# Will this change to a Trainium2 kernel pass its check?

The kernel runs 3 model parts in a row (fastc, vitl, phimoe) on the 8 cores of one Trainium2 chip. It is written with Tile and Bass and kept as a source tree under src/, which a build step joins into one file. The check builds it, runs it in the instruction-level simulator with the race detector on, and compares the outputs with a reference. The source before the change passes.

## The change

~~~diff
--- a/src/common/attend.py
+++ b/src/common/attend.py
@@ -84,13 +84,10 @@
         lag = {"fill": 0, "neg": 1, "put": 1, "pv": 3, "back": 4}
         steps = [(what, t - lag[what] + ((what, g) in s.early), g) for t in range(-1, tiles + 4) for what, g in s.order]
         steps = [step for step in steps if 0 <= step[1] < tiles]
-        idle = {("fill", 0): 6, ("fill", 1): 4, ("fill", 2): 3}
+        idle = {("fill", 0): 2, ("fill", 1): 2, ("fill", 2): 1}
         for what, j, g in steps:
             if what == "neg" and ("fill", j) in idle:
                 warm(idle["fill", j], out[:])
-            if what in ("pv", "back") and j >= tiles - 2:
-                f.red.wait(nc.tensor, fills * tiles)
-                warm(2, rows[0][:])
             {"fill": lambda: fill(j, g), "neg": lambda: turn(j, "neg"), "put": lambda: put(j, g), "pv": lambda: pv(j), "back": lambda: turn(j, "back")}[what]()
         order = [spec for group in s.fills for spec in group]
         for j in range(tiles + 3):
--- /dev/null
+++ b/src/common/late.py
@@ -0,0 +1,10 @@
+class Late:
+    def __init__(self, rows, make):
+        self.rows, self.make, self.tile = rows, make, None
+    def __call__(self):
+        if self.tile is None:
+            self.tile = self.make()
+        return self.tile
+def ready(tile):
+    return Late(tile.shape[0], lambda: tile)
+
--- a/src/common/norm.py
+++ b/src/common/norm.py
@@ -37,7 +37,8 @@
                 c = i * half + k
                 engine = nc.vector if i and func is Act.Identity else nc.scalar
                 affine(kit, engine, h[:, c, cols], turned[i][:, k, cols], gain(c), bias(c), func)
-    for t, x in enumerate(tiles):
+    for t, tile in enumerate(tiles):
+        x = tile()
         z = zone.tile(f"{name}_z{t}", [x.shape[0], chunks * 128], BF)
         normalize(kit, zone, x, z[:], eps, f"{name}{t}", nc.scalar if t else None)
         if t < len(hooks):
--- a/src/fastc/attn.py
+++ b/src/fastc/attn.py
@@ -2,6 +2,7 @@
 from src.common.attend import Shape, attend
 from src.common.base import BF, F32, P, Alu
 from src.common.exchange import scatter
+from src.common.late import Late
 from src.common.project import down
 from src.common.warm import warm
 from src.fastc import config as C
@@ -40,10 +41,9 @@
     down(kit, groups, lambda c, part: window[:, c, part], lambda c: wo[:, c, :], 8, env.rows["o"][:])
     env.stream.done("o")
     env.stream.refill()
-    news = []
-    for t, (x, y) in enumerate(zip(tiles, (y0, y1))):
-        new = keep.tile(f"fo_x{t}", x.shape, F32)
-        nc.vector.tensor_tensor(out=new[:], in0=y[:], in1=x[:], op=Alu.add)
-        news.append(new)
-    return news
+    def new_x(t, y):
+        new = keep.tile(f"fo_x{t}", y.shape, F32)
+        nc.vector.tensor_tensor(out=new[:], in0=y[:], in1=tiles[t]()[:], op=Alu.add)
+        return new
+    return [Late(y.shape[0], lambda t=t, y=y: new_x(t, y)) for t, y in enumerate((y0, y1))]
 
--- a/src/fastc/conv.py
+++ b/src/fastc/conv.py
@@ -1,4 +1,5 @@
 from src.common.base import BF, F32, P, Act, Alu
+from src.common.late import Late
 from src.common.norm import normed
 from src.common.project import down
 from src.fastc import config as C
@@ -7,7 +8,7 @@
 def gate(kit, env, tiles, zone):
     nc, cols = kit.nc, env.cols
     u = zone.tile("u", [P, C.KC, C.WIN], BF)
-    h = normed(kit, zone, NORM, [x[:] for x in tiles], C.WINDOW, C.WIN, C.KC, lambda c: cols("g_c", c), lambda c: cols("b_c", c), C.EPS, "gate", early=True, idle=((0, 7), (14, 7)))
+    h = normed(kit, zone, NORM, [lambda t=t: t()[:] for t in tiles], C.WINDOW, C.WIN, C.KC, lambda c: cols("g_c", c), lambda c: cols("b_c", c), C.EPS, "gate", early=True, idle=((0, 7), (7, 7)))
     w = env.stream.get("pw1")[:].rearrange("p (k n) -> p k n", k=4)
     for m in range(C.KC):
         both = kit.arena.bank(f"both{m}", [P, 2, C.WIN], F32, BOTH[m])
@@ -34,17 +35,16 @@
         for c in range(C.KC):
             for j in range(C.TAPS):
                 nc.tensor.matmul(out[:, c * P : (c + 1) * P], lhsT=u[:, c, first + j : first + j + n], rhs=env.diag[:, j * C.KC + c, :], start=j == 0, stop=j == C.TAPS - 1)
-        taps.append(out[:])
-    s = normed(kit, zone, NORM, taps, FROM_TAPS, 168, C.KC, lambda c: cols("g_dw", c), lambda c: cols("b_dw", c), C.EPS, "dw", func=Act.Silu, early=True, idle=((0, 7), (5, 7)))
+        taps.append(lambda out=out: out[:])
+    s = normed(kit, zone, NORM, taps, FROM_TAPS, 168, C.KC, lambda c: cols("g_dw", c), lambda c: cols("b_dw", c), C.EPS, "dw", func=Act.Silu, early=True, idle=((0, 7), (3, 7)))
     w = env.stream.get("vp")[:, 2048:4096].rearrange("p (k n) -> p k n", k=4)
     ys = [arena.bank(f"pw2_y{t}", [n, C.D], F32, OUT[t]) for t, n in enumerate((P, 40))]
     down(kit, [[(ys[0][:], C.ALL)], [(ys[1][:], slice(P, 168))]], lambda c, part: s[:, c, part], lambda c: w[:, c, :], C.KC, env.rows["pw2"][:])
     env.stream.done("vp")
     env.stream.refill()
-    news = []
-    for t, (x, y) in enumerate(zip(tiles, ys)):
+    def new_x(t, y):
         new = keep.tile(f"pw2_x{t}", y.shape, F32)
-        nc.vector.tensor_tensor(out=new[:], in0=y[:], in1=x[0 : y.shape[0], :], op=Alu.add)
-        news.append(new)
-    return news
+        nc.vector.tensor_tensor(out=new[:], in0=y[:], in1=tiles[t]()[0 : y.shape[0], :], op=Alu.add)
+        return new
+    return [Late(y.shape[0], lambda t=t, y=y: new_x(t, y)) for t, y in enumerate(ys)]
 
--- a/src/fastc/ffn.py
+++ b/src/fastc/ffn.py
@@ -1,11 +1,12 @@
 from src.common.base import BF, F32, Act, Alu
+from src.common.late import Late
 from src.common.norm import normed
 from src.common.project import down
 from src.fastc import config as C
 NORM, PRE, OUT = (0, 1), (2, 3, 4, 5), (6, 7)
-def ffn(kit, env, name, tiles, picks, width, parts, zone, keep, hooks=(), between=None):
+def ffn(kit, env, name, tiles, picks, width, parts, zone, keep, hooks=()):
     nc, cols, stream, arena = kit.nc, env.cols, env.stream, kit.arena
-    h = normed(kit, zone, NORM, [x[:] for x in tiles], picks, width, C.KC, lambda c: cols("g_" + name, c), lambda c: cols("b_" + name, c), C.EPS, name, early=True, idle=((0, 7), (12, 7)), hooks=hooks)
+    h = normed(kit, zone, NORM, [lambda t=t: t()[:] for t in tiles], picks, width, C.KC, lambda c: cols("g_" + name, c), lambda c: cols("b_" + name, c), C.EPS, name, early=True, idle=((0, 7), (6, 7)), hooks=hooks)
     hid = zone.tile(name + "_hid", [128, 16, width], BF)
     for m in range(16):
         up = stream.get(f"{name}u{m // 8}")[:].rearrange("p (k n) -> p k n", k=4)
@@ -18,12 +19,11 @@
     ys = [arena.bank(f"{name}_y{t}", [n, C.D], F32, OUT[t]) for t, n in enumerate(rows_of)]
     wd = [stream.get(f"{name}d{i}")[:].rearrange("p (k n) -> p k n", k=8) for i in range(2)]
     groups = [[(ys[t][rows, :], part) for rows, part in parts[t]] for t in range(2)]
-    down(kit, groups, lambda c, part: hid[:, c, part], lambda c: wd[c // 8][:, c % 8, :], 16, env.rows[name][:], between)
+    down(kit, groups, lambda c, part: hid[:, c, part], lambda c: wd[c // 8][:, c % 8, :], 16, env.rows[name][:])
     stream.done(name + "d0", name + "d1")
-    news = []
-    for t, (x, y) in enumerate(zip(tiles, ys)):
+    def new_x(t, y):
         new = keep.tile(f"{name}_x{t}", y.shape, F32)
-        nc.vector.scalar_tensor_tensor(out=new[:], in0=y[:], scalar=0.5, in1=x[0 : y.shape[0]], op0=Alu.mult, op1=Alu.add)
-        news.append(new)
-    return news
+        nc.vector.scalar_tensor_tensor(out=new[:], in0=y[:], scalar=0.5, in1=tiles[t]()[0 : y.shape[0]], op0=Alu.mult, op1=Alu.add)
+        return new
+    return [Late(y.shape[0], lambda t=t, y=y: new_x(t, y)) for t, y in enumerate(ys)]
 
--- a/src/fastc/layer.py
+++ b/src/fastc/layer.py
@@ -1,5 +1,6 @@
 from src.common.base import BF, F32, P, Alu, Env, row
 from src.common.consts import load_column, load_row, signed_swap
+from src.common.late import ready
 from src.common.rank0 import collect
 from src.common.warm import spread_row, warm
 from src.fastc import config as C
@@ -15,7 +16,7 @@
 def begin(kit, stream, const, temp, keep):
     env = Env()
     env.stream = stream
-    env.x = load_x(kit, temp)
+    env.x = [ready(x) for x in load_x(kit, temp)]
     env.first = first_columns(kit).load(const, temp, 0, kit.nc.scalar)
     env.rows = {"f1": load_row(kit, kit.arena.rows, "row_f1", kit.ins["fastc_b_f1down"], kit.nc.scalar)}
     start_qkv(kit, env, keep)
@@ -67,8 +68,8 @@
     x = conv(kit, env, x, arena.left.restart(), arena.keep.restart())
     x = ffn(kit, env, "f2", x, C.OWNED, C.OWN, OWN_PARTS, arena.right.restart(), arena.keep)
     env.stream.refill()
-    y0 = final(kit, env, 0, x[0], arena.left.restart(), arena.keep)
-    return y0, lambda: publish(kit, y0, final(kit, env, 1, x[1], arena.left, arena.keep))
+    y0 = final(kit, env, 0, x[0](), arena.left.restart(), arena.keep)
+    return y0, lambda: publish(kit, y0, final(kit, env, 1, x[1](), arena.left, arena.keep))
 def publish(kit, b, a):
     nc = kit.nc
     full = nc.dram_tensor("y0_full", [C.T, C.D], BF)
--- a/src/fastc/qkv.py
+++ b/src/fastc/qkv.py
@@ -50,7 +50,7 @@
     nc.vector.memset(env.ka[C.E : C.E + 1, :, :, :], 1.0)
 def qkv(kit, env, tiles, zone):
     nc, cols = kit.nc, env.cols
-    h = normed(kit, zone, NORM, [x[:] for x in tiles], C.OWNED, C.OWN, C.KC, lambda c: cols("g_a", c), lambda c: cols("b_a", c), C.EPS, "qkv", early=True, idle=((0, 7), (14, 7)))
+    h = normed(kit, zone, NORM, [lambda t=t: t()[:] for t in tiles], C.OWNED, C.OWN, C.KC, lambda c: cols("g_a", c), lambda c: cols("b_a", c), C.EPS, "qkv", early=True, idle=((0, 7), (7, 7)))
     qk, vb, va = zone.tile("s_qk", [P, C.HEADS, C.OWN], BF), zone.tile("s_vb", [P, C.HEADS, C.E], BF), zone.tile("s_va", [32, C.HEADS, C.E], BF)
     product, turn = rotated(kit, env, h, zone, qk)
     product(0)
--- a/src/phimoe/layer.py
+++ b/src/phimoe/layer.py
@@ -56,8 +56,8 @@
     return {
         0: [lambda: last.send(vit.h, x)],
         2: [attn.clear, end.clear],
-        7: [last.up],
-        9: [last.down],
+        8: [last.up],
+        10: [last.down],
         15: [last.total],
         16: [norm.center],
         17: [norm.scale],
--- a/src/vitl/mlp.py
+++ b/src/vitl/mlp.py
@@ -7,7 +7,7 @@
 LAG = 2
 def start(kit, env, x, zone):
     nc, cols = kit.nc, env.cols
-    env.h = normed(kit, zone, NORM, [x[:]], [[(ALL, ALL, ALL)]], P, C.KC, lambda c: cols("g_m", c), lambda c: cols("b_m", c), C.EPS, "vm", idle=((12, 7),))
+    env.h = normed(kit, zone, NORM, [lambda: x[:]], [[(ALL, ALL, ALL)]], P, C.KC, lambda c: cols("g_m", c), lambda c: cols("b_m", c), C.EPS, "vm", idle=((7, 7),))
     env.bias = zone.tile("vm_bias", [P, 32], F32)
     twice = cols.tile[:, cols.at["b_up"] : cols.at["b_up"] + 64]
     nc.gpsimd.tensor_scalar(out=env.bias[:], in0=twice[:, bass.ds(kit.pid * 4, 32)], scalar1=C.SLOPE, scalar2=None, op0=Alu.mult)
~~~

## Review

The diff turns tiles into callables inside normed, and moves residual adds to the first call. The question is which callers of normed, ffn, hooks and between exist in src, and whether each passes callables after the change.

~~~text
$ grep -rnE 'normed\(|ffn\(|between|hooks|env\.x\b|load_x|normalize\(' src
src/vitl/mlp.py:10:    env.h = normed(kit, zone, NORM, [x[:]], [[(ALL, ALL, ALL)]], P, C.KC, lambda c: cols("g_m", c), lambda c: cols("b_m", c), C.EPS, "vm", idle=((12, 7),))
src/vitl/qkv.py:11:    normalize(kit, zone, y0[:], z[:], C.EPS, "vn")
src/common/norm.py:5:def normalize(kit, zone, x, z, eps, name, engine=None):
src/common/norm.py:28:def normed(kit, zone, banks, tiles, picks, width, chunks, gain, bias, eps, name, func=Act.Identity, early=False, idle=(), hooks=()):
src/common/norm.py:42:        normalize(kit, zone, x, z[:], eps, f"{name}{t}", nc.scalar if t else None)
src/common/norm.py:43:        if t < len(hooks):
src/common/norm.py:44:            hooks[t]()
src/common/project.py:1:def down(kit, groups, lhs, rhs, chunks, bias=None, between=None):
src/common/project.py:4:        if i == 1 and between:
src/common/project.py:5:            between()
src/fastc/layer.py:10:from src.fastc.load import Rotation, diagonals, halo_mask, load_x
src/fastc/layer.py:18:    env.x = load_x(kit, temp)
src/fastc/layer.py:44:    hooks = (env.first.turn, lambda: interleave(kit, env, arena.right))
src/fastc/layer.py:47:    x = ffn(kit, env, "f1", env.x, C.WINDOW, C.WIN, PARTS, arena.left, arena.keep, hooks)
src/fastc/layer.py:68:    x = ffn(kit, env, "f2", x, C.OWNED, C.OWN, OWN_PARTS, arena.right.restart(), arena.keep)
src/fastc/final.py:7:    normalize(kit, zone, x[:], z[:], C.EPS, f"fin{t}")
src/fastc/conv.py:10:    h = normed(kit, zone, NORM, [x[:] for x in tiles], C.WINDOW, C.WIN, C.KC, lambda c: cols("g_c", c), lambda c: cols("b_c", c), C.EPS, "gate", early=True, idle=((0, 7), (14, 7)))
src/fastc/conv.py:38:    s = normed(kit, zone, NORM, taps, FROM_TAPS, 168, C.KC, lambda c: cols("g_dw", c), lambda c: cols("b_dw", c), C.EPS, "dw", func=Act.Silu, early=True, idle=((0, 7), (5, 7)))
src/fastc/ffn.py:6:def ffn(kit, env, name, tiles, picks, width, parts, zone, keep, hooks=(), between=None):
src/fastc/ffn.py:8:    h = normed(kit, zone, NORM, [x[:] for x in tiles], picks, width, C.KC, lambda c: cols("g_" + name, c), lambda c: cols("b_" + name, c), C.EPS, name, early=True, idle=((0, 7), (12, 7)), hooks=hooks)
src/fastc/ffn.py:21:    down(kit, groups, lambda c, part: hid[:, c, part], lambda c: wd[c // 8][:, c % 8, :], 16, env.rows[name][:], between)
src/fastc/load.py:4:def load_x(kit, zone):
src/fastc/qkv.py:53:    h = normed(kit, zone, NORM, [x[:] for x in tiles], C.OWNED, C.OWN, C.KC, lambda c: cols("g_a", c), lambda c: cols("b_a", c), C.EPS, "qkv", early=True, idle=((0, 7), (14, 7)))
~~~

The grep shows the normed calls in vitl/mlp.py:10, fastc/conv.py:10 and 38, ffn.py:8 and qkv.py:53, all rewritten by the diff. Where inside normed is the deferred add now emitted relative to zone tiles and engine work? This follows from the diff hunk in norm.py.

~~~text
$ cat -n src/common/norm.py | sed -n '1,52p'
1	from src.common.base import BF, F32, Act, Alu
2	from src.common.warm import warm
3	CHUNK = 512
4	BANK = 512
5	def normalize(kit, zone, x, z, eps, name, engine=None):
6	    nc = kit.nc
7	    n, d = x.shape
8	    parts = d // CHUNK
9	    stats = zone.tile(name + "_st", [n, parts * 6], F32)
10	    for c in range(parts):
11	        nc.vector.bn_stats(out=stats[:, c * 6 : c * 6 + 6], in_=x[:, c * CHUNK : (c + 1) * CHUNK])
12	    mv = zone.tile(name + "_mv", [n, 2], F32)
13	    nc.vector.bn_aggr(out=mv[:], in_=stats[:])
14	    rs = zone.tile(name + "_rs", [n, 1], F32)
15	    nc.vector.tensor_scalar(out=mv[:, 1:2], in0=mv[:, 1:2], scalar1=eps, scalar2=None, op0=Alu.add)
16	    nc.gpsimd.tensor_tensor(out=rs[:], in0=mv[:, 1:2], in1=kit.power[0:n, :], op=Alu.pow)
17	    if engine is nc.scalar:
18	        shift = zone.tile(name + "_nm", [n, 1], F32)
19	        nc.vector.tensor_scalar(out=shift[:], in0=mv[:, 0:1], scalar1=-1.0, scalar2=rs[:], op0=Alu.mult, op1=Alu.mult)
20	        nc.scalar.activation(out=z, in_=x, func=Act.Identity, scale=rs[:], bias=shift[:])
21	    else:
22	        (engine or nc.vector).tensor_scalar(out=z, in0=x, scalar1=mv[:, 0:1], scalar2=rs[:], op0=Alu.subtract, op1=Alu.mult)
23	def affine(kit, engine, out, in_, gain, bias, func=Act.Identity):
24	    if engine is kit.nc.scalar:
25	        engine.activation(out=out, in_=in_, func=func, scale=gain, bias=bias)
26	    else:
27	        engine.tensor_scalar(out=out, in0=in_, scalar1=gain, scalar2=bias, op0=Alu.mult, op1=Alu.add)
28	def normed(kit, zone, banks, tiles, picks, width, chunks, gain, bias, eps, name, func=Act.Identity, early=False, idle=(), hooks=()):
29	    nc = kit.nc
30	    half = chunks // 2
31	    turned = [kit.arena.bank(f"{name}_t{i}", [128, half, width], F32, b) for i, b in enumerate(banks)]
32	    assert half * width <= BANK
33	    h = zone.tile(name + "_h", [128, chunks, width], BF)
34	    def empty(cols):
35	        for k in range(half):
36	            for i in range(2):
37	                c = i * half + k
38	                engine = nc.vector if i and func is Act.Identity else nc.scalar
39	                affine(kit, engine, h[:, c, cols], turned[i][:, k, cols], gain(c), bias(c), func)
40	    for t, x in enumerate(tiles):
41	        z = zone.tile(f"{name}_z{t}", [x.shape[0], chunks * 128], BF)
42	        normalize(kit, zone, x, z[:], eps, f"{name}{t}", nc.scalar if t else None)
43	        if t < len(hooks):
44	            hooks[t]()
45	        if t < len(idle):
46	            warm(kit, *idle[t], f"{name}{t}")
47	        for c in range(chunks):
48	            for part, tokens, cols in picks[t]:
49	                nc.tensor.matmul(turned[c // half][:, c % half, cols], lhsT=z[part, c * 128 : (c + 1) * 128], rhs=kit.ident[part, tokens], start=True, stop=True)
50	        if early:
51	            empty(picks[t][0][2])
52	    if not early:
~~~

The same diff passes Late objects through the layer. Which arena does each stage restart, and when, compared with the first call of each Late tile? This follows from the hunks of fastc/layer.py.

~~~text
$ cat -n src/fastc/layer.py | sed -n '1,80p'
1	from src.common.base import BF, F32, P, Alu, Env, row
2	from src.common.consts import load_column, load_row, signed_swap
3	from src.common.rank0 import collect
4	from src.common.warm import spread_row, warm
5	from src.fastc import config as C
6	from src.fastc.attn import attention, start_mixed
7	from src.fastc.conv import conv
8	from src.fastc.ffn import ffn
9	from src.fastc.final import final
10	from src.fastc.load import Rotation, diagonals, halo_mask, load_x
11	from src.fastc.qkv import interleave, qkv, start_qkv
12	from src.fastc.weights import columns, first_columns
13	PARTS = [[(C.ALL, C.ALL)], [(slice(0, C.N1), slice(P, C.WIN))]]
14	OWN_PARTS = [[(C.ALL, C.ALL)], [(C.TO_A, slice(120, C.OWN))]]
15	def begin(kit, stream, const, temp, keep):
16	    env = Env()
17	    env.stream = stream
18	    env.x = load_x(kit, temp)
19	    env.first = first_columns(kit).load(const, temp, 0, kit.nc.scalar)
20	    env.rows = {"f1": load_row(kit, kit.arena.rows, "row_f1", kit.ins["fastc_b_f1down"], kit.nc.scalar)}
21	    start_qkv(kit, env, keep)
22	    env.swap = signed_swap(kit, const, 32, "swap32")
23	    env.mask = halo_mask(kit, const)
24	    return env
25	def prepare_columns(kit, env, const, temp):
26	    env.more = columns(kit).load(const, temp, 2, kit.nc.scalar)
27	def prepare_qkv(kit, env, const, temp):
28	    nc, ins = kit.nc, kit.ins
29	    env.rotation = Rotation(kit, const, temp, 3)
30	    env.row_qk = kit.arena.rows.tile("row_qk", [1, 2 * C.D], BF)
31	    both = env.row_qk[:].rearrange("p (h t e) -> p h t e", t=2, e=C.E)
32	    for t, name in enumerate("qk"):
33	        nc.gpsimd.dma_start(out=both[:, :, t, :], in_=row(ins["fastc_b_" + name]).rearrange("p (h e) -> p h e", e=C.E))
34	def prepare(kit, env, const, temp):
35	    nc, ins = kit.nc, kit.ins
36	    for key, name in (("f2", "b_f2down"), ("o", "b_o"), ("pw2", "b_pw2"), ("pw1", "b_pw1")):
37	        env.rows[key] = load_row(kit, kit.arena.rows, "row_" + key, ins["fastc_" + name], nc.gpsimd)
38	    env.rows["g_out"], env.rows["b_out"] = (load_row(kit, temp, "row_" + n, ins["fastc_" + n], nc.gpsimd) for n in ("g_out", "b_out"))
39	    env.bv = load_column(kit, const, "fbv", ins["fastc_b_v"], nc.gpsimd)
40	def run(kit, env, prepare_others, turn_others):
41	    arena = kit.arena
42	    prepare_columns(kit, env, arena.const, arena.right)
43	    prepare_qkv(kit, env, arena.const, arena.right)
44	    hooks = (env.first.turn, lambda: interleave(kit, env, arena.right))
45	    warm(kit, 30, 7, "start")
46	    env.cols = env.first
47	    x = ffn(kit, env, "f1", env.x, C.WINDOW, C.WIN, PARTS, arena.left, arena.keep, hooks)
48	    env.more.turn()
49	    env.rotation.turn()
50	    env.stream.done("qk")
51	    env.cols = env.more
52	    env.half_bias = arena.const.tile("half_bias", [P, C.KC], F32)
53	    at = env.cols.at["b_pw1"] + C.KC
54	    kit.nc.gpsimd.tensor_scalar(out=env.half_bias[:], in0=env.cols.tile[:, at : at + C.KC], scalar1=0.5, scalar2=None, op0=Alu.mult)
55	    qkv(kit, env, x, arena.left.restart())
56	    env.stream.refill(upto=18)
57	    prepare(kit, env, arena.const, arena.keep)
58	    env.diag = diagonals(kit, arena.right.restart(), env.cols)
59	    start_mixed(kit, env, arena.right)
60	    prepare_others()
61	    def meanwhile():
62	        for n, bank in (("g_out", 2), ("b_out", 3)):
63	            setattr(env, n, arena.rows.tile("f" + n, [P, C.D], BF))
64	            spread_row(kit, getattr(env, n)[:], env.rows[n], bank, n)
65	        turn_others()
66	    x = attention(kit, env, x, arena.left.restart(), arena.right, meanwhile)
67	    x = conv(kit, env, x, arena.left.restart(), arena.keep.restart())
68	    x = ffn(kit, env, "f2", x, C.OWNED, C.OWN, OWN_PARTS, arena.right.restart(), arena.keep)
69	    env.stream.refill()
70	    y0 = final(kit, env, 0, x[0], arena.left.restart(), arena.keep)
71	    return y0, lambda: publish(kit, y0, final(kit, env, 1, x[1], arena.left, arena.keep))
72	def publish(kit, b, a):
73	    nc = kit.nc
74	    full = nc.dram_tensor("y0_full", [C.T, C.D], BF)
75	    out = kit.outs[0]
76	    nc.gpsimd.dma_start(out=out[0:32, :], in_=a[C.A_ROWS, :])
77	    nc.gpsimd.dma_start(out=out[256 : 256 + P, :], in_=b[:])
78	    def store():
79	        for rows in (slice(32, 256), slice(256 + P, C.T)):
80	            nc.gpsimd.dma_start(out=out[rows, :], in_=full[rows, :])
~~~

norm.py:33 allocates the h tile before the loop in which tile() would run. In layer.py:67 and 68, restart() on keep and right is evaluated before conv and ffn, so it may precede deferred adds that read f1_x or fo_x. Where is restart defined?

~~~text
$ grep -rnE 'class |def (restart|tile|bank|release|__init__|clear)|restart\(|arena\.keep|\.bank\(' src
src/main.py:15:def tile_stack_fastc_vitl_phimoe_kernel(tc, ins, outs):
src/vitl/layer.py:21:    keep = arena.right.restart()
src/vitl/layer.py:22:    qkv(kit, env, y0, arena.left.restart(), keep)
src/vitl/layer.py:28:    x = attention(kit, env, y0, arena.left.restart(), keep, meanwhile)
src/vitl/layer.py:29:    start(kit, env, x, arena.left.restart())
src/vitl/layer.py:32:    mlp(kit, env, arena.left, arena.keep, steps, lambda y1, half: publish_y1(kit, full, y1, half))
src/vitl/mlp.py:20:    ys = [arena.bank(f"vm_y{s}", [P, 512], F32, OUT[s]) for s in range(2)]
src/vitl/mlp.py:32:                pre = arena.bank(f"vm_pre{m}", [P, P], F32, PRE[m % 3])
src/vitl/attn.py:31:        y = kit.arena.bank(f"vo_y{s}", [P, 512], F32, OUT[s])
src/vitl/qkv.py:13:    turned = kit.arena.bank("v_zt", [P, C.HALF, P], F32, NORM)
src/vitl/qkv.py:30:            out = arena.bank(f"{n}ps{m}", [P, P], F32, QK[i % 4])
src/vitl/qkv.py:42:        out = arena.bank(f"vps{s}", [P, 512], F32, V[s])
src/schedule.py:22:        env = fastc.begin(kit, stream, arena.const, arena.right, arena.keep)
src/common/norm.py:31:    turned = [kit.arena.bank(f"{name}_t{i}", [128, half, width], F32, b) for i, b in enumerate(banks)]
src/common/warm.py:3:    scratch = kit.arena.bank("warm_" + name, [P, 512], F32, bank)
src/common/warm.py:8:    ps = kit.arena.bank("spread_" + name, [P, n], F32, bank)
src/common/base.py:9:class Kit:
src/common/base.py:10:    def __init__(self, tc, ins, outs, arena):
src/common/base.py:14:class Env:
src/common/arena.py:7:class Zone:
src/common/arena.py:8:    def __init__(self, pool, name, start, size):
src/common/arena.py:10:    def tile(self, name, shape, dtype, at=None):
src/common/arena.py:20:    def restart(self, at=0):
src/common/arena.py:26:class Arena:
src/common/arena.py:27:    def __init__(self, sbuf, psum):
src/common/arena.py:34:    def bank(self, name, shape, dtype, bank):
src/common/arena.py:36:    def banks(self, name, shape, dtype, numbers):
src/common/arena.py:37:        return [self.bank(f"{name}{i}", shape, dtype, n) for i, n in enumerate(numbers)]
src/common/flow.py:1:class Flow:
src/common/flow.py:2:    def __init__(self, sem):
src/common/flow.py:12:class Flows:
src/common/flow.py:13:    def __init__(self, kit, prefix, names):
src/common/stream.py:5:class Load:
src/common/stream.py:6:    def __init__(self, key, *pieces):
src/common/stream.py:8:class Stream:
src/common/stream.py:9:    def __init__(self, kit, loads):
src/common/consts.py:34:class Columns:
src/common/consts.py:35:    def __init__(self, kit, name):
src/common/consts.py:59:        turned = kit.arena.bank(self.name + "_turned", [P, self.n], F32, self.bank)
src/common/attend.py:5:class Shape:
(101 lines in all)
~~~

restart is at arena.py:20. Does it only reset a cursor, and does the library then place a new tile over a live one by overlap, waiting on earlier accesses? This follows from layer.py:67-70 and the grep of restart.

~~~text
$ cat -n src/common/arena.py | sed -n '1,60p'
1	from src.common.base import F32, P
2	KB = 1024
3	SLOTS, SLOT_BYTES = 14, 8 * KB
4	PLAN = (("const", 13 * KB), ("rows", 11 * KB), ("ring", SLOTS * SLOT_BYTES), ("keep", 14 * KB), ("left", 19 * KB), ("right", 22 * KB))
5	BANK = 2 * KB
6	SIZE = {"dt.bfloat16": 2, "dt.float32": 4}
7	class Zone:
8	    def __init__(self, pool, name, start, size):
9	        self.pool, self.name, self.start, self.size, self.used, self.most = pool, name, start, size, 0, 0
10	    def tile(self, name, shape, dtype, at=None):
11	        width = SIZE[str(dtype)]
12	        for n in shape[1:]:
13	            width *= n
14	        at = self.used if at is None else at
15	        end = at + (width + 31) // 32 * 32
16	        assert end <= self.size, f"zone {self.name}: {name} ends at {end} of {self.size}"
17	        self.used = max(self.used, end)
18	        self.most = max(self.most, self.used)
19	        return self.pool.tile(list(shape), dtype, name=name, offset=self.start + at)
20	    def restart(self, at=0):
21	        self.used = at
22	        return self
23	    def part(self, start, size):
24	        assert start + size <= self.size
25	        return Zone(self.pool, f"{self.name}+{start}", self.start + start, size)
26	class Arena:
27	    def __init__(self, sbuf, psum):
28	        self.psum, self.zones, at = psum, {}, 0
29	        for name, size in PLAN:
30	            self.zones[name] = Zone(sbuf, name, at, size)
31	            at += size
32	    def __getattr__(self, name):
33	        return self.zones[name]
34	    def bank(self, name, shape, dtype, bank):
35	        return self.psum.tile(list(shape), dtype, name=name, offset=bank * BANK)
36	    def banks(self, name, shape, dtype, numbers):
37	        return [self.bank(f"{name}{i}", shape, dtype, n) for i, n in enumerate(numbers)]
~~~

Beside the cursor, the deferred adds of attention read tiles given by the layer. What order of tile placement does fastc attention have in its keep zone, and in which PSUM banks do y0 and y1 lie? This follows from the fastc/attn.py hunk.

~~~text
$ cat -n src/fastc/attn.py | sed -n '1,49p'
1	from concourse import bass
2	from src.common.attend import Shape, attend
3	from src.common.base import BF, F32, P, Alu
4	from src.common.exchange import scatter
5	from src.common.project import down
6	from src.common.warm import warm
7	from src.fastc import config as C
8	SHIFT = 4
9	OUT = (0, 1)
10	ORDER = [("fill", 1), ("neg", 0), ("pv", 0), ("fill", 2), ("put", 0), ("put", 1), ("fill", 0), ("back", 0), ("put", 2)]
11	def start_mixed(kit, env, keep):
12	    env.mixed = keep.tile("mixed", [C.E, C.T + 2 * SHIFT], BF)
13	    kit.nc.gpsimd.memset(env.mixed[:, 0:SHIFT], 0.0)
14	    kit.nc.gpsimd.memset(env.mixed[:, SHIFT + C.T :], 0.0)
15	def attention(kit, env, tiles, zone, keep, meanwhile):
16	    nc, q, k, v, mixed = kit.nc, env.q, env.k, env.v, env.mixed
17	    ka = env.ka[:].rearrange("p t r i -> p t (r i)")
18	    shape = Shape(
19	        name="fa", heads=[0], q_tiles=10, k_tiles=10, scale=0.125, order=ORDER, early=[("fill", 0)], warm=22, filler=0,
20	        fills=[[(0, 0, 512)], [(0, 512, 1024)], [(0, 1024, 1280)]], stacks=[[(0, range(0, 4))], [(0, range(4, 8))], [(0, range(8, 10))]],
21	        q=lambda h, j: q[:, j * P : (j + 1) * P], raw=lambda h, j: q[:, j * P : (j + 1) * P], keys=lambda h: k[:].rearrange("p r c -> p (r c)"),
22	        k=lambda h, i: k[:, i, 0:P] if i < 8 else ka[:, i - 8, :], value=lambda h, i: v[:, i, :], row=lambda j: q[C.E : C.E + 1, j * P : (j + 1) * P],
23	        values=lambda out: out[:, 0 : C.E].unsqueeze(1), sums=lambda out: out[:, C.E : C.E + 1], tiles=[q, k, env.ka, v, mixed, env.bv],
24	    )
25	    attend(kit, shape, zone, lambda j: mixed[:, SHIFT + j * P : SHIFT + (j + 1) * P], env.bv[:])
26	    window = keep.tile("window", [C.E, 8, C.WIN], BF)
27	    def windows(first, step, width):
28	        m = mixed[:, first : first + width]
29	        return bass.AP(m.tensor, m.offset, [list(m.ap[0]), [step, 8], [1, width]])
30	    scatter(kit, [(window[:, :, 0 : C.AL], "p R c", windows(SHIFT + 256, 128, C.AL), "p S c"),
31	                  (window[:, :, C.AL : C.BL], "p R c", windows(SHIFT - 4, 32, 40), "p S c"),
32	                  (window[:, :, C.BL :], "p R c", windows(SHIFT + 252, 128, 4), "p S c")])
33	    warm(kit, 4, 4, "fo")
34	    meanwhile()
35	    env.stream.arrival(window, window[0:1, 0, 0:1])
36	    env.stream.refill()
37	    wo = env.stream.get("o")[0 : C.E, :].rearrange("p (h n) -> p h n", h=8)
38	    y0, y1 = (kit.arena.bank(f"fo_y{t}", [n, C.D], F32, OUT[t]) for t, n in enumerate((P, C.N1)))
39	    groups = [[(y0[:], C.ALL)], [(y1[:], slice(P, C.WIN))]]
40	    down(kit, groups, lambda c, part: window[:, c, part], lambda c: wo[:, c, :], 8, env.rows["o"][:])
41	    env.stream.done("o")
42	    env.stream.refill()
43	    news = []
44	    for t, (x, y) in enumerate(zip(tiles, (y0, y1))):
45	        new = keep.tile(f"fo_x{t}", x.shape, F32)
46	        nc.vector.tensor_tensor(out=new[:], in0=y[:], in1=x[:], op=Alu.add)
47	        news.append(new)
48	    return news
~~~

The conv hunk moves the pw2_x adds past the end of conv. Which PSUM banks and zone tiles does conv use between its normed calls and its own last add? This follows from the fastc/conv.py hunk.

~~~text
$ cat -n src/fastc/conv.py | sed -n '1,50p'
1	from src.common.base import BF, F32, P, Act, Alu
2	from src.common.norm import normed
3	from src.common.project import down
4	from src.fastc import config as C
5	NORM, BOTH, TAPS, OUT = (2, 3), (4, 5, 6, 7), (0, 1), (4, 5)
6	FROM_TAPS = [[(C.ALL, C.ALL, C.ALL)], [(C.TO_A, C.TO_A, slice(P, 168))]]
7	def gate(kit, env, tiles, zone):
8	    nc, cols = kit.nc, env.cols
9	    u = zone.tile("u", [P, C.KC, C.WIN], BF)
10	    h = normed(kit, zone, NORM, [x[:] for x in tiles], C.WINDOW, C.WIN, C.KC, lambda c: cols("g_c", c), lambda c: cols("b_c", c), C.EPS, "gate", early=True, idle=((0, 7), (14, 7)))
11	    w = env.stream.get("pw1")[:].rearrange("p (k n) -> p k n", k=4)
12	    for m in range(C.KC):
13	        both = kit.arena.bank(f"both{m}", [P, 2, C.WIN], F32, BOTH[m])
14	        for s in (1, 0):
15	            at = s * C.D + m * P
16	            if s == 0:
17	                nc.tensor.matmul(both[:, 0, :], lhsT=env.rows["pw1"][:, at : at + P], rhs=kit.ones[0:1, 0 : C.WIN], start=True, stop=False)
18	            for k in range(C.KC):
19	                nc.tensor.matmul(both[:, s, :], lhsT=w[:, k, at : at + P], rhs=h[:, k, :], start=s == 1 and k == 0, stop=k == C.KC - 1)
20	        th = zone.tile(f"th{m}", [P, C.WIN], F32)
21	        nc.scalar.activation(out=th[:], in_=both[:, 1, :], func=Act.Tanh, scale=0.5, bias=env.half_bias[:, m : m + 1])
22	        for to, part in ((slice(C.CONV_B, C.WIN), slice(0, C.BL)), (slice(0, C.CONV_B), slice(C.BL, C.WIN))):
23	            nc.vector.scalar_tensor_tensor(out=u[:, m, to], in0=th[:, part], scalar=1.0, in1=both[:, 0, part], op0=Alu.add, op1=Alu.mult)
24	    env.stream.done("pw1")
25	    edge = u[:, :, C.CONV_BR : C.CONV_A]
26	    nc.vector.tensor_tensor(out=edge, in0=edge, in1=env.mask[:].unsqueeze(1).to_broadcast([P, C.KC, 8]), op=Alu.mult)
27	    return u
28	def conv(kit, env, tiles, zone, keep):
29	    nc, cols, arena = kit.nc, env.cols, kit.arena
30	    u = gate(kit, env, tiles, zone)
31	    taps = []
32	    for t, (first, n) in enumerate(((0, P), (C.CONV_A - 12, 40))):
33	        out = arena.bank(f"taps{t}", [n, C.D], F32, TAPS[t])
34	        for c in range(C.KC):
35	            for j in range(C.TAPS):
36	                nc.tensor.matmul(out[:, c * P : (c + 1) * P], lhsT=u[:, c, first + j : first + j + n], rhs=env.diag[:, j * C.KC + c, :], start=j == 0, stop=j == C.TAPS - 1)
37	        taps.append(out[:])
38	    s = normed(kit, zone, NORM, taps, FROM_TAPS, 168, C.KC, lambda c: cols("g_dw", c), lambda c: cols("b_dw", c), C.EPS, "dw", func=Act.Silu, early=True, idle=((0, 7), (5, 7)))
39	    w = env.stream.get("vp")[:, 2048:4096].rearrange("p (k n) -> p k n", k=4)
40	    ys = [arena.bank(f"pw2_y{t}", [n, C.D], F32, OUT[t]) for t, n in enumerate((P, 40))]
41	    down(kit, [[(ys[0][:], C.ALL)], [(ys[1][:], slice(P, 168))]], lambda c, part: s[:, c, part], lambda c: w[:, c, :], C.KC, env.rows["pw2"][:])
42	    env.stream.done("vp")
43	    env.stream.refill()
44	    news = []
45	    for t, (x, y) in enumerate(zip(tiles, ys)):
46	        new = keep.tile(f"pw2_x{t}", y.shape, F32)
47	        nc.vector.tensor_tensor(out=new[:], in0=y[:], in1=x[0 : y.shape[0], :], op=Alu.add)
48	        news.append(new)
49	    return news
~~~

Arena.py places tiles at fixed offsets with no ownership of its own. Hazards: ffn puts its y banks at 6 and 7 (diff context), idle warms use bank 7, and layer.py:71 defers x[1]() into a lambda. Does warm allocate bank 7 at count 0?

~~~text
$ cat -n src/common/warm.py | sed -n '1,20p'
1	from src.common.base import F32, P
2	def warm(kit, n, bank, name):
3	    scratch = kit.arena.bank("warm_" + name, [P, 512], F32, bank)
4	    for _ in range(n):
5	        kit.nc.tensor.matmul(scratch[:], lhsT=kit.ones[:, 0:P], rhs=kit.ones[:], start=True, stop=True)
6	def spread_row(kit, out, row, bank, name):
7	    n = row.shape[1]
8	    ps = kit.arena.bank("spread_" + name, [P, n], F32, bank)
9	    for c in range(0, n, 512):
10	        kit.nc.tensor.matmul(ps[:, c : c + 512], lhsT=kit.ones[0:1, 0:P], rhs=row[:, c : c + 512], start=True, stop=True)
11	    kit.nc.scalar.copy(out=out, in_=ps[:])
~~~

Beside the warm, bank numbers and the caller of the publish lambda decide whether f2_y1 outlives its bank. Which banks do final, vitl/qkv.py, Columns and Rotation name, and how is fastc.run's second result used?

~~~text
$ grep -rnE '^[A-Z0-9, ]+ = |fastc\.(run|begin)|publish|final\(|\bbank=|self\.bank|columns\(|Columns\(|\.load\(|vitl\.|vit\.|phimoe\.|interleave|first_columns|^def (run|start|qkv|normed)|y0\b' src
src/main.py:3:HEAD = ("core_a", "core_b")
src/vitl/config.py:1:T, D, FF, HEADS, E = 1024, 1024, 4096, 16, 64
src/vitl/config.py:2:KC = D // 128
src/vitl/config.py:3:HALF = 4
src/vitl/config.py:4:EPS = 1e-5
src/vitl/config.py:5:SLOPE = 1.702
src/vitl/layer.py:6:from src.vitl.attn import attention
src/vitl/layer.py:7:from src.vitl.mlp import mlp, start
src/vitl/layer.py:8:from src.vitl.qkv import qkv
src/vitl/layer.py:9:from src.vitl.weights import columns
src/vitl/layer.py:14:    env.cols = columns(kit).load(const, temp, 7, nc.gpsimd)
src/vitl/layer.py:19:def run(kit, env, y0, publish, meanwhile, beside):
src/vitl/layer.py:22:    qkv(kit, env, y0, arena.left.restart(), keep)
src/vitl/layer.py:25:    publish()
src/vitl/layer.py:28:    x = attention(kit, env, y0, arena.left.restart(), keep, meanwhile)
src/vitl/layer.py:32:    mlp(kit, env, arena.left, arena.keep, steps, lambda y1, half: publish_y1(kit, full, y1, half))
src/vitl/layer.py:33:def publish_y1(kit, full, y1, half):
src/vitl/mlp.py:5:NORM, PRE, OUT = (2, 3), (4, 5, 6), (0, 1)
src/vitl/mlp.py:6:ALL = slice(0, P)
src/vitl/mlp.py:7:LAG = 2
src/vitl/mlp.py:8:def start(kit, env, x, zone):
src/vitl/attn.py:7:OUT = (0, 1)
src/vitl/attn.py:8:ORDER = [("fill", 0), ("neg", 0), ("pv", 0), ("fill", 1), ("put", 0), ("back", 0), ("put", 1)]
src/vitl/attn.py:9:def attention(kit, env, y0, zone, keep, meanwhile):
src/vitl/attn.py:33:        nc.vector.tensor_tensor(out=x[:, s * 512 : (s + 1) * 512], in0=y[:], in1=y0[:], op=Alu.add)
src/vitl/weights.py:21:def columns(kit):
src/vitl/weights.py:22:    c = Columns(kit, "vcols")
src/vitl/qkv.py:6:NORM, QK, V = 0, (1, 2, 3, 4), (5, 6)
src/vitl/qkv.py:7:SLOT = 2 * C.E + 4
src/vitl/qkv.py:8:def hidden(kit, env, y0, zone):
src/vitl/qkv.py:11:    normalize(kit, zone, y0[:], z[:], C.EPS, "vn")
src/vitl/qkv.py:20:def qkv(kit, env, y0, zone, keep):
src/vitl/qkv.py:24:    h = hidden(kit, env, y0, zone)
src/schedule.py:8:from src.phimoe.weights import loads as phimoe_loads
src/schedule.py:10:from src.vitl.weights import loads as vitl_loads
src/schedule.py:11:TAIL = "vu0 vu1 vl0 vr0 kpast vu2 vu3 vl2 pq0 pq1 pkv vu4 vl4 vu5 vpast vu6 po0 vu7 vl6 po1 vr2 vr4 vr6"
src/schedule.py:16:def run(tc, ins, outs):
src/schedule.py:22:        env = fastc.begin(kit, stream, arena.const, arena.right, arena.keep)
src/schedule.py:26:            others.append(vitl.prepare(kit, stream, arena.const, arena.right))
src/schedule.py:27:            others.append(phimoe.prepare(kit, stream, arena.const, arena.right))
(143 lines in all)
~~~

The grep for restart listed lines 21, 22, 28, 29 and 32 of vitl/layer.py, which restarts right and left around qkv after fastc has returned. At what point are the stages of vitl run relative to the publish callable of fastc?

~~~text
$ cat -n src/vitl/layer.py | sed -n '1,50p'
1	from src.common.base import BF, POOL, SP, P, Env
2	from src.common.consts import load_column, load_row
3	from src.common.rank0 import collect
4	from src.common.warm import spread_row
5	from src.vitl import config as C
6	from src.vitl.attn import attention
7	from src.vitl.mlp import mlp, start
8	from src.vitl.qkv import qkv
9	from src.vitl.weights import columns
10	def prepare(kit, stream, const, temp):
11	    nc, ins = kit.nc, kit.ins
12	    env = Env()
13	    env.stream = stream
14	    env.cols = columns(kit).load(const, temp, 7, nc.gpsimd)
15	    env.row_o = load_row(kit, const, "v_row_o", ins["vitl_b_o"], nc.gpsimd)
16	    env.row_down = load_row(kit, const, "v_row_down", ins["vitl_b_down"], nc.gpsimd)
17	    env.bv = load_column(kit, const, "v_bv", ins["vitl_b_v"], nc.gpsimd)
18	    return env
19	def run(kit, env, y0, publish, meanwhile, beside):
20	    arena = kit.arena
21	    keep = arena.right.restart()
22	    qkv(kit, env, y0, arena.left.restart(), keep)
23	    env.stream.arrival(env.v, env.v[0:1, 0, 2:3])
24	    env.stream.refill(upto=32)
25	    publish()
26	    env.b_down = arena.rows.tile("v_b_down", [P, C.D], BF, at=8704)
27	    spread_row(kit, env.b_down[:], env.row_down, 6, "b_down")
28	    x = attention(kit, env, y0, arena.left.restart(), keep, meanwhile)
29	    start(kit, env, x, arena.left.restart())
30	    steps = beside(x)
31	    full = arena.ring.tile("y1_full", [P, 8, C.D], BF, at=8 * 1024)
32	    mlp(kit, env, arena.left, arena.keep, steps, lambda y1, half: publish_y1(kit, full, y1, half))
33	def publish_y1(kit, full, y1, half):
34	    nc, cols = kit.nc, slice(half * 512, (half + 1) * 512)
35	    rows = kit.outs[1][:, :].rearrange("(r p) c -> p r c", p=P)
36	    nc.sync.dma_start(out=rows[:, 0, cols], in_=y1[:, cols])
37	    store = lambda: nc.sync.dma_start(out=rows[:, 1:8, cols], in_=full[:, 1:8, cols])
38	    collect(kit, [(lambda r: full[:, r, cols], full[:, :, cols], y1[:, cols])], then=store, engines=(POOL, SP), stream=f"y1{half}")
~~~

warm.py:3 allocates scratch in its bank even at count 0, so warm_qkv0 is placed in bank 7 ahead of the f1_y1 add. In vitl/layer.py:22-25 qkv precedes publish, whose first act is x[1](). What uses bank 7 inside vitl qkv?

~~~text
$ cat -n src/vitl/qkv.py | sed -n '1,60p'
1	from src.common.base import BF, F32, P, Act, Alu
2	from src.common.exchange import scatter
3	from src.common.norm import affine, normalize
4	from src.common.warm import warm
5	from src.vitl import config as C
6	NORM, QK, V = 0, (1, 2, 3, 4), (5, 6)
7	SLOT = 2 * C.E + 4
8	def hidden(kit, env, y0, zone):
9	    nc, cols = kit.nc, env.cols
10	    z = zone.tile("v_z", [P, 512], BF)
11	    normalize(kit, zone, y0[:], z[:], C.EPS, "vn")
12	    warm(kit, 6, 7, "vn")
13	    turned = kit.arena.bank("v_zt", [P, C.HALF, P], F32, NORM)
14	    for c in range(C.HALF):
15	        nc.tensor.matmul(turned[:, c, :], lhsT=z[:, c * P : (c + 1) * P], rhs=kit.ident[:], start=True, stop=True)
16	    h = zone.tile("v_h", [P, C.KC, P], BF)
17	    for c in range(C.KC):
18	        affine(kit, nc.scalar if c < C.HALF else nc.vector, h[:, c, :], turned[:, c % C.HALF, :], cols("g_a", c), cols("b_a", c))
19	    return h
20	def qkv(kit, env, y0, zone, keep):
21	    nc, cols, stream, arena = kit.nc, env.cols, env.stream, kit.arena
22	    env.q, env.k, env.v = keep.tile("vq", [P, 8, P], BF), keep.tile("vk", [P, 8, P], BF), keep.tile("vv", [P, 8, SLOT], BF)
23	    nc.gpsimd.memset(env.v[:], 1.0)
24	    h = hidden(kit, env, y0, zone)
25	    sends, i = {}, 0
26	    for n in "qk":
27	        sends[n] = zone.tile("s_" + n, [P, 8, P], BF)
28	        for m in range(8):
29	            w = stream.get(f"v{n}{m // 4}")[:].rearrange("p (k n) -> p k n", k=8)
30	            out = arena.bank(f"{n}ps{m}", [P, P], F32, QK[i % 4])
31	            i += 1
32	            for c in range(C.KC):
33	                nc.tensor.matmul(out[:], lhsT=w[:, c, (m % 4) * P : (m % 4 + 1) * P], rhs=h[:, c, :], start=c == 0, stop=c == C.KC - 1)
34	            if m % 2:
35	                nc.vector.tensor_scalar(out=sends[n][:, m, :], in0=out[:], scalar1=cols("b_" + n, m), scalar2=None, op0=Alu.add)
36	            else:
37	                nc.scalar.activation(out=sends[n][:, m, :], in_=out[:], func=Act.Identity, bias=cols("b_" + n, m))
38	        stream.done(f"v{n}0", f"v{n}1")
39	    sends["v"] = zone.tile("s_v", [P, 8, P], BF)
40	    for s in range(2):
41	        w = stream.get(f"vv{s}")[:].rearrange("p (k n) -> p k n", k=8)
42	        out = arena.bank(f"vps{s}", [P, 512], F32, V[s])
43	        for c in range(C.KC):
44	            nc.tensor.matmul(out[:], lhsT=h[:, c, :], rhs=w[:, c, :], start=c == 0, stop=c == C.KC - 1)
45	        nc.scalar.copy(out=sends["v"][:, 4 * s : 4 * s + 4, :], in_=out[:].rearrange("p (a b) -> p a b", b=P))
46	    stream.done("vv0", "vv1")
47	    scatter(kit, [(env.q[:], "p R c", sends["q"][:], "p S c"), (env.k[:], "p R c", sends["k"][:], "p S c")],
48	            [(env.v[:, :, 2 : 2 + 2 * C.E], "p R c", sends["v"][:], "p S c")])
~~~

The last look was opened on vitl qkv and its answer stands beside this one. For either overlap the library decides: what does a pool do with a live tile when a later tile is placed at an overlapping offset, and with a later access to it?

~~~text
$ grep -rnE '[Oo]verlap|released|[Dd]eadlock|use.after|stale' docs
(library or docs, not printed)
~~~

The vitl lines show six real warm matmuls on bank 7 at qkv.py:12, before layer.py:25 calls publish. The docs grep pointed to a Tile page on compile-time deadlocks, unread, and did not answer the placement question. Does the check stop on this order?

## Verdict

1. The change defers each residual add to the first call of its Late tile, so the PSUM bank of y must last until then, where ffn, attention and conv used to emit the adds before returning.
2. Attention's adds: y lies in banks 0 and 1, while gate turns in 2 and 3 and warms 7. f1_x in keep is read inside gate, before conv places pw2_x there. Closed. Conv's adds: y lies in 4 and 5, and f2 turns in 0 and 1 first. The cursor restart moves no bytes (arena.py:20). The distance of fo_x from f2_h in right was not computed, so it stays open with low weight.
3. f1_y1 in bank 7: norm.py:46 allocates warm_qkv0 there before the second add, but at count 0 without a write (warm.py:3-5). Open, smaller.
4. f2_y1 in bank 7 weighs most. x[1]() sits in the publish lambda (layer.py:71). vitl/layer.py:22 runs qkv first, and vitl/qkv.py:12 issues six warm matmuls into bank 7. publish, with the f2_x1 add, follows at vitl/layer.py:25.
5. Likely, Tile makes the first warm write wait for the release of f2_y1, hence for the add. On the vector engine the add stands behind the vector affines of qkv.py:18, which need the matmuls of line 15, which stand behind the warm. That is a cycle. The release rule was not read, so a bad read remains the alternative.

Forecast: deadlock.

## The check

~~~text
tile_stack_fastc_vitl_phimoe.py: 38 modules, 1468 lines
E   concourse.bass_interp.DeadlockException: Deadlock detected!
E   Tile w26_2156 (needed by I-4904, InstRemoteWaitInc from src/common/stream.py:26) is waiting for a slot of tag 'offset=122880 bytes=8192 bufs=1 align_bytes=32' of pool 'sbuf' (bufs=1); all of that tag's slots are held by w12_636.
E   Tile w27_2162 (needed by I-4909, InstRemoteWaitInc from src/common/stream.py:26) is waiting for a slot of tag 'offset=131072 bytes=8192 bufs=1 align_bytes=32' of pool 'sbuf' (bufs=1); all of that tag's slots are held by w13_642.
E   Tile w32_3277 (needed by I-4974, InstRemoteWaitInc from src/common/stream.py:26) is waiting for a slot of tag 'offset=57344 bytes=8192 bufs=1 align_bytes=32' of pool 'sbuf' (bufs=1); all of that tag's slots are held by w18_1431.
E   Tile w28_2168 (needed by I-4914, InstRemoteWaitInc from src/common/stream.py:26) is waiting for a slot of tag 'offset=24576 bytes=8192 bufs=1 align_bytes=32' of pool 'sbuf' (bufs=1); all of that tag's slots are held by w14_647.
E   Tile w29_2173 (needed by I-4919, InstRemoteWaitInc from src/common/stream.py:26) is waiting for a slot of tag 'offset=32768 bytes=8192 bufs=1 align_bytes=32' of pool 'sbuf' (bufs=1); all of that tag's slots are held by w15_652.
E   Tile w30_2178 (needed by I-4924, InstRemoteWaitInc from src/common/stream.py:26) is waiting for a slot of tag 'offset=40960 bytes=8192 bufs=1 align_bytes=32' of pool 'sbuf' (bufs=1); all of that tag's slots are held by w16_657.
E   Tile w31_2184 (needed by I-4929, InstRemoteWaitInc from src/common/stream.py:26) is waiting for a slot of tag 'offset=49152 bytes=8192 bufs=1 align_bytes=32' of pool 'sbuf' (bufs=1); all of that tag's slots are held by w17_662.
E   Tile w34_3443 (needed by I-4984, InstRemoteWaitInc from src/common/stream.py:26) is waiting for a slot of tag 'offset=73728 bytes=8192 bufs=1 align_bytes=32' of pool 'sbuf' (bufs=1); all of that tag's slots are held by w20_1702.
E   Tile w35_3588 (needed by I-4990, InstRemoteWaitInc from src/common/stream.py:26) is waiting for a slot of tag 'offset=81920 bytes=8192 bufs=1 align_bytes=32' of pool 'sbuf' (bufs=1); all of that tag's slots are held by w21_1707.
E   Tile w33_3284 (needed by I-4979, InstRemoteWaitInc from src/common/stream.py:26) is waiting for a slot of tag 'offset=65536 bytes=8192 bufs=1 align_bytes=32' of pool 'sbuf' (bufs=1); all of that tag's slots are held by w19_1697.
E   Tile w36_3594 (needed by I-4995, InstRemoteWaitInc from src/common/stream.py:26) is waiting for a slot of tag 'offset=90112 bytes=8192 bufs=1 align_bytes=32' of pool 'sbuf' (bufs=1); all of that tag's slots are held by w22_1896.
E   Tile w37_3599 (needed by I-5000, InstRemoteWaitInc from src/common/stream.py:26) is waiting for a slot of tag 'offset=98304 bytes=8192 bufs=1 align_bytes=32' of pool 'sbuf' (bufs=1); all of that tag's slots are held by w23_1902.
E   Tile w38_3604 (needed by I-5005, InstRemoteWaitInc from src/common/stream.py:26) is waiting for a slot of tag 'offset=106496 bytes=8192 bufs=1 align_bytes=32' of pool 'sbuf' (bufs=1); all of that tag's slots are held by w24_1908.
E   Tile warm_vn_1945 (needed by I-1946, InstMatmult from src/common/warm.py:5) is waiting for a slot of tag 'offset=14336 bytes=2048 bufs=1 align_bytes=32' of pool 'psum' (bufs=1); all of that tag's slots are held by f2_y1_1861.
E   Tile w39_3664 (needed by I-5010, InstRemoteWaitInc from src/common/stream.py:26) is waiting for a slot of tag 'offset=114688 bytes=8192 bufs=1 align_bytes=32' of pool 'sbuf' (bufs=1); all of that tag's slots are held by w25_1913.
E   If the tiles on a line above must be live at the same time, raise bufs= for their tag or give some of them another tag.
E   If tiles on the same bytes must be live at the same time, give one of them other bytes, for example with offset= or a larger ring window.
Core 0 deadlocked waiting for tile slot w26_2156 (space=SB, bytes=1048576, tag=Some("offset=122880 bytes=8192 bufs=1 align_bytes=32_sbuf_95")) in I-4904
Core 0 deadlocked waiting for tile slot w27_2162 (space=SB, bytes=1048576, tag=Some("offset=131072 bytes=8192 bufs=1 align_bytes=32_sbuf_95")) in I-4909
Core 0 deadlocked waiting for tile slot w32_3277 (space=SB, bytes=1048576, tag=Some("offset=57344 bytes=8192 bufs=1 align_bytes=32_sbuf_95")) in I-4974
Core 0 deadlocked waiting for tile slot w28_2168 (space=SB, bytes=1048576, tag=Some("offset=24576 bytes=8192 bufs=1 align_bytes=32_sbuf_95")) in I-4914
Core 0 deadlocked waiting for tile slot w29_2173 (space=SB, bytes=1048576, tag=Some("offset=32768 bytes=8192 bufs=1 align_bytes=32_sbuf_95")) in I-4919
Core 0 deadlocked waiting for tile slot w30_2178 (space=SB, bytes=1048576, tag=Some("offset=40960 bytes=8192 bufs=1 align_bytes=32_sbuf_95")) in I-4924
Core 0 deadlocked waiting for tile slot w31_2184 (space=SB, bytes=1048576, tag=Some("offset=49152 bytes=8192 bufs=1 align_bytes=32_sbuf_95")) in I-4929
Core 0 deadlocked waiting for tile slot w34_3443 (space=SB, bytes=1048576, tag=Some("offset=73728 bytes=8192 bufs=1 align_bytes=32_sbuf_95")) in I-4984
Core 0 deadlocked waiting for tile slot w35_3588 (space=SB, bytes=1048576, tag=Some("offset=81920 bytes=8192 bufs=1 align_bytes=32_sbuf_95")) in I-4990
Core 0 deadlocked waiting for tile slot w33_3284 (space=SB, bytes=1048576, tag=Some("offset=65536 bytes=8192 bufs=1 align_bytes=32_sbuf_95")) in I-4979
Core 0 deadlocked waiting for tile slot w36_3594 (space=SB, bytes=1048576, tag=Some("offset=90112 bytes=8192 bufs=1 align_bytes=32_sbuf_95")) in I-4995
Core 0 deadlocked waiting for tile slot w37_3599 (space=SB, bytes=1048576, tag=Some("offset=98304 bytes=8192 bufs=1 align_bytes=32_sbuf_95")) in I-5000
Core 0 deadlocked waiting for tile slot w38_3604 (space=SB, bytes=1048576, tag=Some("offset=106496 bytes=8192 bufs=1 align_bytes=32_sbuf_95")) in I-5005
Core 0 deadlocked waiting for tile slot warm_vn_1945 (space=PSUM, bytes=262144, tag=Some("offset=14336 bytes=2048 bufs=1 align_bytes=32_psum_98")) in I-1946
Core 0 deadlocked waiting for tile slot w39_3664 (space=SB, bytes=1048576, tag=Some("offset=114688 bytes=8192 bufs=1 align_bytes=32_sbuf_95")) in I-5010
(cores stuck: [0]; every core's waits and its program are in check.log)
1 failed
~~~

## Finding the cause

The build names warm_vn waiting for the bank at offset 14336, held by f2_y1. One possible cure is to give that warm another bank. Which other warm, spread_row or bank uses exist in src that could take bank 7 or bank 5 near final and vitl qkv?

~~~text
$ grep -rnE 'warm\(kit|spread_row\(|\.banks?\(|psum|final\(' src
src/vitl/layer.py:27:    spread_row(kit, env.b_down[:], env.row_down, 6, "b_down")
src/vitl/mlp.py:20:    ys = [arena.bank(f"vm_y{s}", [P, 512], F32, OUT[s]) for s in range(2)]
src/vitl/mlp.py:32:                pre = arena.bank(f"vm_pre{m}", [P, P], F32, PRE[m % 3])
src/vitl/attn.py:24:    warm(kit, 3, 7, "vo")
src/vitl/attn.py:31:        y = kit.arena.bank(f"vo_y{s}", [P, 512], F32, OUT[s])
src/vitl/qkv.py:12:    warm(kit, 6, 7, "vn")
src/vitl/qkv.py:13:    turned = kit.arena.bank("v_zt", [P, C.HALF, P], F32, NORM)
src/vitl/qkv.py:30:            out = arena.bank(f"{n}ps{m}", [P, P], F32, QK[i % 4])
src/vitl/qkv.py:42:        out = arena.bank(f"vps{s}", [P, 512], F32, V[s])
src/schedule.py:17:    with tc.sbuf_pool(name="sbuf", bufs=1) as sbuf, tc.psum_pool(name="psum", bufs=1) as psum, tc.manual_schedule(engines={PE, POOL, DVE, ACT}):
src/schedule.py:18:        arena = Arena(sbuf, psum)
src/common/norm.py:31:    turned = [kit.arena.bank(f"{name}_t{i}", [128, half, width], F32, b) for i, b in enumerate(banks)]
src/common/norm.py:47:            warm(kit, *idle[t], f"{name}{t}")
src/common/warm.py:2:def warm(kit, n, bank, name):
src/common/warm.py:3:    scratch = kit.arena.bank("warm_" + name, [P, 512], F32, bank)
src/common/warm.py:6:def spread_row(kit, out, row, bank, name):
src/common/warm.py:8:    ps = kit.arena.bank("spread_" + name, [P, n], F32, bank)
src/common/arena.py:27:    def __init__(self, sbuf, psum):
src/common/arena.py:28:        self.psum, self.zones, at = psum, {}, 0
src/common/arena.py:35:        return self.psum.tile(list(shape), dtype, name=name, offset=bank * BANK)
src/common/arena.py:37:        return [self.bank(f"{name}{i}", shape, dtype, n) for i, n in enumerate(numbers)]
src/common/consts.py:59:        turned = kit.arena.bank(self.name + "_turned", [P, self.n], F32, self.bank)
src/common/attend.py:14:    rows, stack = (arena.banks(f"{n}_{kind}", [P, 512], F32, range(at, at + size)) for kind, at, size in (("rows", 0, ring), ("stack", 3, RING)))
src/common/attend.py:15:    out, turned = arena.bank(n + "_out", [P, 512], F32, 6), arena.bank(n + "_turn", [P, 512], F32, 7)
src/common/attend.py:16:    back = turned if heads == 2 else arena.bank(n + "_back", [P, 512], F32, 2)
src/phimoe/norm.py:11:        mean = kit.arena.bank("n_mean", [P, C.B], F32, MEAN)
src/phimoe/norm.py:20:        var = kit.arena.bank("n_var", [C.B, 1], F32, VAR)
src/phimoe/norm.py:31:        spread = kit.arena.bank("n_spread", [P, C.B], F32, SPREAD)
src/phimoe/layer.py:43:        out = kit.arena.bank(f"kt{i}", [P, 2, C.S], F32, 2 + i % 6)
src/phimoe/last.py:21:        pre = kit.arena.bank("l_pre", [P, 4, C.B], F32, UP)
src/phimoe/last.py:31:        out = kit.arena.bank("l_down", [P, KC, C.B], F32, DOWN)
src/phimoe/last.py:46:        out = kit.arena.bank("l_total", [P, KC, C.B], F32, TOTAL)
src/phimoe/attn.py:17:        s = kit.arena.bank("p_s", [ROWS, C.S + 1], F32, SCORES)
src/phimoe/attn.py:33:        turned = kit.arena.bank("p_pt", [P, 2, ROWS], F32, TURN)
src/phimoe/attn.py:36:        spread = kit.arena.bank("p_newps", [C.MINE, ROWS], F32, NEW)
src/phimoe/attn.py:44:        out, new = kit.arena.bank("p_mixps", [P, ROWS], F32, MIX), kit.arena.bank("p_mixnew", [P, ROWS], F32, NEW)
src/phimoe/finish.py:15:            self.out = kit.arena.bank("p_o", [P, C.KC, N], F32, OUT)
src/phimoe/finish.py:29:        both = kit.arena.bank("p_sum", [P, 2, C.KC, N], F32, SUM)
src/phimoe/finish.py:37:            out = kit.arena.bank(f"p_y{n}", [C.B, 512], F32, Y[n])
src/phimoe/qkv.py:11:            self.both = kit.arena.bank("p_qk", [P, 5 * N], F32, QK)
(58 lines in all)
~~~

The warm list stands in the adjoining look. In the final stage of fastc, whose second half is emitted by publish, is anything placed in PSUM or in the left and keep zones that would conflict with tiles placed by vitl qkv?

~~~text
$ cat -n src/fastc/final.py | sed -n '1,30p'
1	from src.common.base import BF, F32, Alu
2	from src.common.norm import normalize
3	from src.fastc import config as C
4	def final(kit, env, t, x, zone, keep):
5	    nc, n = kit.nc, x.shape[0]
6	    z = zone.tile(f"fin_z{t}", [n, C.D], F32)
7	    normalize(kit, zone, x[:], z[:], C.EPS, f"fin{t}")
8	    nc.vector.tensor_tensor(out=z[:], in0=z[:], in1=env.g_out[0:n, :], op=Alu.mult)
9	    y = keep.tile(f"y0_{t}", [n, C.D], BF)
10	    nc.vector.tensor_tensor(out=y[:], in0=z[:], in1=env.b_out[0:n, :], op=Alu.add)
11	    return y
~~~

Final.py places no PSUM tile, and the warm list leaves bank 5 without a tile between the f2 pre-activations (PRE in ffn.py) and vps0 of vitl/qkv.py:42. Does moving the vn warm to bank 5 let the build order the kernel and the check pass?

The message names warm_vn, which needs offset 14336 = 7 x 2048 of psum, bank 7, held by f2_y1. ffn.py places f2_y1 there (OUT = (6, 7)). The change replaced its immediate add by a Late tile, and the changed last line of run in fastc/layer.py calls x[1]() only inside the publish lambda. vitl/layer.py runs qkv at line 22, whose hidden warms bank 7 at vitl/qkv.py:12, and calls publish at line 25. The schedule is manual for PE and DVE (schedule.py:17). PE holds at the warm until the f2_x1 add frees f2_y1. On DVE that add stands behind the vector affines of qkv.py:18, which need PE's matmuls of line 15, behind the warm. The stream tiles w26 to w39 listed beside it are likely consequences.

~~~diff
--- a/src/vitl/qkv.py
+++ b/src/vitl/qkv.py
@@ -9,7 +9,7 @@
     nc, cols = kit.nc, env.cols
     z = zone.tile("v_z", [P, 512], BF)
     normalize(kit, zone, y0[:], z[:], C.EPS, "vn")
-    warm(kit, 6, 7, "vn")
+    warm(kit, 6, 5, "vn")
     turned = kit.arena.bank("v_zt", [P, C.HALF, P], F32, NORM)
     for c in range(C.HALF):
         nc.tensor.matmul(turned[:, c, :], lhsT=z[:, c * P : (c + 1) * P], rhs=kit.ident[:], start=True, stop=True)
~~~

The build likely no longer reports warm_vn or the stream tiles, because bank 5 was last held by f2 pre-activations whose readers come earlier, and f2_y1 keeps bank 7 until publish. The kernel likely passes. The remaining doubt is the warm_qkv0 allocation with count 0 over f1_y1, which the message did not name.

~~~text
tile_stack_fastc_vitl_phimoe.py: 38 modules, 1468 lines
Relative error of output 0 in the simulator: 3.741e-03
Relative error of output 1 in the simulator: 4.561e-03
Relative error of output 2 in the simulator: 6.026e-03
1 passed
~~~

## Why

The change leaves the add that reads f2_y1, in PSUM bank 7, to x[1]() inside the publish lambda of src/fastc/layer.py. src/vitl/layer.py calls qkv at line 22 and publish only at line 25, and src/vitl/qkv.py:12 emits six warm matmuls into bank 7 in between. The build stopped with warm_vn waiting for the slot at offset 14336, held by f2_y1. Moving that warm to bank 5 alone made the check pass. The rest of the cycle, through the affines of qkv.py:18, is inferred from the code and not isolated by a run.

In these runs the build stopped with the warm matmuls into bank 7 emitted ahead of the add that reads f2_y1 there, and the kernel passed with that add first or with the warm in bank 5.

Read before the verdict: src/common/norm.py:1-52, src/fastc/layer.py:1-80, src/common/arena.py:1-60, src/fastc/attn.py:1-49, src/fastc/conv.py:1-50, src/common/warm.py:1-20, src/vitl/layer.py:1-50, src/vitl/qkv.py:1-60.
